# Will this change to a Trainium2 kernel pass its check?

The kernel runs 3 model parts in a row (ditxl, bertb, codegen350) on the 8 cores of one Trainium2 chip. It is written with Tile and Bass and kept as a source tree under src/, which a build step joins into one file. The check builds it, runs it in the instruction-level simulator with the race detector on, and compares the outputs with a reference. The source before the change passes.

## The change

~~~diff
--- a/src/bertb/layer.py
+++ b/src/bertb/layer.py
@@ -18,9 +18,10 @@
     ditxl.y_send(c)
     qkv.residual(c)
     proj.pool(c)
+    mlp.pool(c)
     prep.turn(c, c.pool, 0, c.s.ct_pool)
     prep.twice(c)
-    mlp.pool(c)
+    mlp.y_send(c)
     c.pool.wait_ge(c.s.tx, SENDS * c.pool.remote_dma_broadcast_local_sem_inc)
     prep.clear(c)
     qkv.pe(c)
@@ -29,9 +30,8 @@
     proj.pe(c)
     mlp.up_pe(c)
     mlp.down_pe(c)
-    prep.keys_pe(c, range(6))
     mlp.columns_pe(c)
-    prep.keys_pe(c, range(6, prep.FILLS))
+    prep.keys_pe(c, range(prep.FILLS))
     warm(c, 6, c.a["ck"][:, 0, :, :].rearrange("p h f -> p (h f)"), bank=6)
     preload(c, AF.Exp)
     for m in range(6):
@@ -43,7 +43,7 @@
     steps(c, DVE, {"S": attn.max_dve, "T": attn.turn_dve, "X": attn.mix_dve})
     proj.dve(c)
     mlp.up_dve(c)
+    mlp.dve(c)
     prep.turn(c, c.dve, 1, c.s.ct_dve)
-    mlp.dve(c)
     prep.keys_out(c, prep.ON_DVE)
 
--- a/src/bertb/mlp.py
+++ b/src/bertb/mlp.py
@@ -63,8 +63,9 @@
     norms.rstd(c, a["brstd"][:], a["bmv"][:, 1:2], EPS).then_inc(s.b_pool, 1)
     g.wait_ge(s.bd_dve, 5)
     exchange.gather(c, a["bxT3_all"][:], a["bxT3"][:], s.rx_x3)
-    g.wait_ge(s.rx_x3, exchange.PER_SEND)
-    exchange.gather_rows(c, y_all(c)[:, :], a["by"][:], s.rx_y1)
+def y_send(c):
+    c.pool.wait_ge(c.s.rx_x3, exchange.PER_SEND)
+    exchange.gather_rows(c, y_all(c)[:, :], c.a["by"][:], c.s.rx_y1)
 def y_all(c):
     return c.a.dram("by_dram", (T, D), BF)
 
~~~

## Review

The change moves mlp.pool before prep.turn on the Pool queue, splits y_send out, moves prep.keys_pe behind mlp.columns_pe, and swaps mlp.dve with prep.turn on DVE. What is the full order of each engine in layer.py?

~~~text
$ cat -n src/bertb/layer.py | sed -n '1,70p'
1	from concourse import mybir
2	from src.common.blocks import preload, warm
3	from src.common.order import steps
4	from src.bertb import attn, loads, mlp, proj, qkv
5	from src.codegen350 import loads as codegen, prep
6	from src.ditxl import mlp as ditxl
7	AF = mybir.ActivationFunctionType
8	SENDS = 15
9	PE = "S0 S1 S2 S3 T0 S4 T1 S5 T2 X0 T3 T4 T5 X1"
10	DVE = "S0 S1 S2 T0 S3 T1 S4 T2 S5 T3 X0 T4 T5 X1"
11	def run(c):
12	    loads.vectors(c)
13	    qkv.values_sp(c)
14	    loads.late(c)
15	    codegen.run(c)
16	    codegen.late(c)
17	    qkv.pool(c)
18	    ditxl.y_send(c)
19	    qkv.residual(c)
20	    proj.pool(c)
21	    prep.turn(c, c.pool, 0, c.s.ct_pool)
22	    prep.twice(c)
23	    mlp.pool(c)
24	    c.pool.wait_ge(c.s.tx, SENDS * c.pool.remote_dma_broadcast_local_sem_inc)
25	    prep.clear(c)
26	    qkv.pe(c)
27	    warm(c, 8, c.a["bw_qkv"][:, 0, 0, 0:512])
28	    steps(c, PE, {"S": attn.scores_pe, "T": attn.turn_pe, "X": attn.mix_pe})
29	    proj.pe(c)
30	    mlp.up_pe(c)
31	    mlp.down_pe(c)
32	    prep.keys_pe(c, range(6))
33	    mlp.columns_pe(c)
34	    prep.keys_pe(c, range(6, prep.FILLS))
35	    warm(c, 6, c.a["ck"][:, 0, :, :].rearrange("p h f -> p (h f)"), bank=6)
36	    preload(c, AF.Exp)
37	    for m in range(6):
38	        attn.exp_act(c, m)
39	    preload(c, AF.Gelu_apprx_tanh)
40	    mlp.up_act(c)
41	    prep.keys_out(c, (0, 1, 2, 3, 4, 5, 6, 8, 10))
42	    qkv.dve(c)
43	    steps(c, DVE, {"S": attn.max_dve, "T": attn.turn_dve, "X": attn.mix_dve})
44	    proj.dve(c)
45	    mlp.up_dve(c)
46	    prep.turn(c, c.dve, 1, c.s.ct_dve)
47	    mlp.dve(c)
48	    prep.keys_out(c, prep.ON_DVE)
~~~

The change edits mlp.py around line 63 by splitting the second gather into y_send. Which waits and increments do the functions of mlp.py hold on each engine?

~~~text
$ cat -n src/bertb/mlp.py | sed -n '1,80p'
1	from concourse import mybir
2	from src.common import exchange, norms
3	from src.common.arena import BF
4	from src.common.blocks import by_tiles, transposes
5	from src.common.stream import landed
6	from src.bertb import proj
7	from src.bertb.config import D, EPS, HM, KT, MY_T, T
8	from src.bertb.loads import AT, parts
9	ALU, AF = mybir.AluOpType, mybir.ActivationFunctionType
10	WIDE = 8 * MY_T
11	OUT = ((6, slice(0, MY_T)), (7, slice(64, 64 + MY_T)))
12	def up_pe(c):
13	    for i in parts("up"):
14	        c.pe.wait_ge(*landed(c, i))
15	    c.pe.wait_ge(c.s.bp_dve, 5)
16	    for i in range(3):
17	        outs = [c.a.bank(3 + i)[:, MY_T * m : MY_T * m + MY_T] for m in range(8)]
18	        w = lambda m, k: c.a["bw_up"][:, k, 128 * (8 * i + m) : 128 * (8 * i + m) + 128]
19	        by_tiles(c.nc, outs, w, lambda m, k: c.a["bx1T"][:, MY_T * k : MY_T * k + MY_T], KT).then_inc(c.s.bu_pe, 1)
20	def up_dve(c):
21	    for i in range(3):
22	        c.dve.wait_ge(c.s.bu_pe, i + 1)
23	        bias = c.a["cols2"][:, 8 * i : 8 * i + 8].unsqueeze(2).to_broadcast([128, 8, MY_T])
24	        ps = c.a.bank(3 + i)[:, 0:WIDE]
25	        c.dve.tensor_tensor(ps.rearrange("p (m t) -> p m t", m=8), ps.rearrange("p (m t) -> p m t", m=8), bias, ALU.add).then_inc(c.s.bu_dve, 1)
26	def up_act(c):
27	    for i in range(3):
28	        c.act.wait_ge(c.s.bu_dve, i + 1)
29	        c.act.activation(c.a["bhidT"][:, WIDE * i : WIDE * i + WIDE], c.a.bank(3 + i)[:, 0:WIDE], AF.Gelu_apprx_tanh).then_inc(c.s.bu_act, 1)
30	def down_pe(c):
31	    for i in parts("down"):
32	        c.pe.wait_ge(*landed(c, i))
33	    c.pe.wait_ge(c.s.bu_act, 3)
34	    lhsTs = [c.a["bhidT"][:, MY_T * m : MY_T * m + MY_T] for m in range(HM)]
35	    proj.two_chunks(c, lhsTs, [c.a["bw_down"][:, m, :] for m in range(HM)], OUT).then_inc(c.s.bd_pe, 1)
36	def columns_pe(c):
37	    c.pe.wait_ge(c.s.bd_dve, 4)
38	    ins = [c.a["bxn"][:, 128 * k : 128 * k + 128] for k in range(KT)]
39	    transposes(c.nc, c.a.bank16(0)[:, 0 : KT * MY_T], ins, c.a["id_b"]).then_inc(c.s.bd_pe, 1)
40	def dve(c):
41	    a, s, v = c.a, c.s, c.dve
42	    v.wait_ge(s.bd_pe, 1)
43	    v.wait_ge(s.b_pool, 4)
44	    proj.add_rows(c, OUT, s.bd_dve, 1)
45	    for n in ("bgm", "bbm"):
46	        v.wait_ge(*landed(c, AT[n]))
47	    v.drain()
48	    v.scalar_tensor_tensor(a["bt"][:], a["bx1"][:], a["bmv"][:, 0:1], a["bgm"][:], op0=ALU.subtract, op1=ALU.mult)
49	    v.wait_ge(s.b_pool, 5)
50	    v.drain()
51	    v.scalar_tensor_tensor(a["by"][:], a["bt"][:], a["brstd"][:], a["bbm"][:], op0=ALU.mult, op1=ALU.add).then_inc(s.bd_dve, 1)
52	    v.drain()
53	    norms.stats(c.nc, a["by"][:], 256, a["bst"][:], a["bmv"][:], again=(0,)).then_inc(s.bd_dve, 1)
54	    v.wait_ge(s.b_pool, 6)
55	    norms.shift_scale(c.nc, a["bxn"][:], a["by"][:], a["bmv"][:, 0:1], a["brstd"][:]).then_inc(s.bd_dve, 1)
56	    v.wait_ge(s.bd_pe, 2)
57	    v.tensor_copy(a["bxT3"][:], a.bank16(0)[:, 0 : KT * MY_T]).then_inc(s.bd_dve, 1)
58	def pool(c):
59	    a, s, g = c.a, c.s, c.pool
60	    g.wait_ge(s.bd_dve, 1)
61	    norms.rstd(c, a["brstd"][:], a["bmv"][:, 1:2], EPS).then_inc(s.b_pool, 1)
62	    g.wait_ge(s.bd_dve, 3)
63	    norms.rstd(c, a["brstd"][:], a["bmv"][:, 1:2], EPS).then_inc(s.b_pool, 1)
64	    g.wait_ge(s.bd_dve, 5)
65	    exchange.gather(c, a["bxT3_all"][:], a["bxT3"][:], s.rx_x3)
66	    g.wait_ge(s.rx_x3, exchange.PER_SEND)
67	    exchange.gather_rows(c, y_all(c)[:, :], a["by"][:], s.rx_y1)
68	def y_all(c):
69	    return c.a.dram("by_dram", (T, D), BF)
~~~

The last results gave the engine orders in layer.py lines 11 to 48, with prep imported from codegen350, and the bd_dve and b_pool counts in mlp.py. Hazards to decide: keys_pe against bank 0 of columns_pe, scratch of turn, exchange ordering, tx count. What do prep.turn, twice, clear, keys_pe and keys_out wait on and touch?

~~~text
$ cat -n src/codegen350/prep.py | sed -n '1,80p'
1	from concourse import mybir
2	from src.common.blocks import transposes
3	from src.common.stream import landed
4	from src.codegen350.config import I, J, TURNED
5	from src.codegen350.loads import AT
6	ALU = mybir.AluOpType
7	FILLS = TURNED // 8
8	BANKS = (1, 2, 3, 4)
9	ON_DVE = (7, 9, 11)
10	def turn(c, engine, which, sem):
11	    a = c.a
12	    for n in ("cos", "sin", "wk" if which else "wq"):
13	        engine.wait_ge(*landed(c, AT[n]))
14	    engine.wait_ge(c.s.bu_pe, 3)
15	    w = a["cw"][:, which].rearrange("p k (h e) -> p (k h) e", h=2)[:, :, 0:32].rearrange("p n (i two) -> p n i two", two=2)
16	    even, odd = w[:, :, :, 0], w[:, :, :, 1]
17	    cos, sin = (a[t][:].unsqueeze(1).to_broadcast([128, 16, 16]) for t in ("ccos", "csin"))
18	    t = a["crot"][:, :, 16 * which : 16 * which + 16]
19	    for i, (x, y) in enumerate(((even, cos), (odd, sin), (odd, cos), (even, sin))):
20	        engine.tensor_tensor(t[:, i], x, y, ALU.mult)
21	    engine.drain()
22	    engine.tensor_tensor(even, t[:, 0], t[:, 1], ALU.subtract)
23	    engine.tensor_tensor(odd, t[:, 2], t[:, 3], ALU.add).then_inc(sem, 1)
24	def twice(c):
25	    c.pool.drain()
26	    for h in (0, 1):
27	        for s in (0, 1):
28	            last = c.pool.tensor_copy(c.a["cwq2"][:, h, :, 64 * s : 64 * s + 64], c.a["cw"][:, 0, :, 64 * h : 64 * h + 64])
29	    last.then_inc(c.s.ct_pool, 1)
30	def clear(c):
31	    for t in ("cqb", "cpb", "cprod"):
32	        last = c.pool.memset(c.a[t][:], 0.0)
33	    last.then_inc(c.s.ct_pool, 1)
34	def done_with(c, n):
35	    return (c.s.ck_dve, ON_DVE.index(n) + 1) if n in ON_DVE else (c.s.ck_act, n + 1 - sum(m < n for m in ON_DVE))
36	def keys_pe(c, fills):
37	    for n in fills:
38	        if n == 0:
39	            for j in range(J):
40	                c.pe.wait_ge(*landed(c, AT[f"k{j}"]))
41	            c.pe.wait_ge(c.s.bu_act, 3)
42	        if n >= 4:
43	            c.pe.wait_ge(*done_with(c, n - 4))
44	        units = [divmod(u, 2) for u in range(8 * n, 8 * n + 8)]
45	        ins = [c.a["ck"][:, g % I, g // I, 128 * pair : 128 * pair + 128] for g, pair in units]
46	        transposes(c.nc, c.a.bank16(BANKS[n % 4]), ins, c.a["id_b"]).then_inc(c.s.ck_pe, 1)
47	def keys_out(c, fills):
48	    for n in fills:
49	        on_dve = n in ON_DVE
50	        (c.dve if on_dve else c.act).wait_ge(c.s.ck_pe, n + 1)
51	        out = c.a["ckT"][:, 8 * n : 8 * n + 8, :].rearrange("p g s -> p (g s)")
52	        (c.dve.tensor_copy if on_dve else c.act.copy)(out, c.a.bank16(BANKS[n % 4])).then_inc(c.s.ck_dve if on_dve else c.s.ck_act, 1)
~~~

The engine orders name ct_pool and ct_dve for the turns, and mlp.py names rx_x3 and rx_y1. Where in src are these semaphores and the names of the key preparation counted and waited on?

~~~text
$ grep -rnE 'ct_pool|ct_dve|rx_x3|rx_y1|\bck_|s\.tx\b|ct_' src
src/ditxl/layer.py:36:    c.pool.wait_ge(c.s.tx, SENDS * c.pool.remote_dma_broadcast_local_sem_inc)
src/schedule.py:17:    late = [(c.s.rx_y, PER_SHARED, "dy_dram"), (c.s.rx_y1, PER_SHARED, "by_dram")]
src/common/order.py:22:        self.__dict__["tc"] = tc
src/common/order.py:24:        self.__dict__[name] = self.tc.alloc_semaphore(f"k_{name}", fresh=name.startswith("rx"))
src/common/order.py:25:        return self.__dict__[name]
src/common/exchange.py:4:    return c.pool.remote_dma_broadcast_einops(out, src, rx, c.s.tx, **how)
src/bertb/layer.py:21:    prep.turn(c, c.pool, 0, c.s.ct_pool)
src/bertb/layer.py:24:    c.pool.wait_ge(c.s.tx, SENDS * c.pool.remote_dma_broadcast_local_sem_inc)
src/bertb/layer.py:46:    prep.turn(c, c.dve, 1, c.s.ct_dve)
src/bertb/mlp.py:65:    exchange.gather(c, a["bxT3_all"][:], a["bxT3"][:], s.rx_x3)
src/bertb/mlp.py:66:    g.wait_ge(s.rx_x3, exchange.PER_SEND)
src/bertb/mlp.py:67:    exchange.gather_rows(c, y_all(c)[:, :], a["by"][:], s.rx_y1)
src/codegen350/layer.py:11:    c.pool.wait_ge(c.s.tx, SENDS * c.pool.remote_dma_broadcast_local_sem_inc)
src/codegen350/attn.py:16:    pe.wait_ge(c.s.ck_act, FILLS - len(ON_DVE))
src/codegen350/attn.py:17:    pe.wait_ge(c.s.ck_dve, len(ON_DVE))
src/codegen350/loads.py:26:    c.sp.wait_ge(c.s.rx_x3, PER_SEND)
src/codegen350/loads.py:32:    c.sp.wait_ge(c.s.rx_y1, PER_SHARED)
src/codegen350/qkv.py:13:    engine.wait_ge(c.s.rx_x3, PER_SEND)
src/codegen350/qkv.py:26:    pe.wait_ge(c.s.ct_pool, 2)
src/codegen350/qkv.py:27:    pe.wait_ge(c.s.ct_dve, 1)
src/codegen350/qkv.py:44:    v.wait_ge(c.s.ct_pool, 3)
src/codegen350/prep.py:29:    last.then_inc(c.s.ct_pool, 1)
src/codegen350/prep.py:33:    last.then_inc(c.s.ct_pool, 1)
src/codegen350/prep.py:35:    return (c.s.ck_dve, ON_DVE.index(n) + 1) if n in ON_DVE else (c.s.ck_act, n + 1 - sum(m < n for m in ON_DVE))
src/codegen350/prep.py:46:        transposes(c.nc, c.a.bank16(BANKS[n % 4]), ins, c.a["id_b"]).then_inc(c.s.ck_pe, 1)
src/codegen350/prep.py:50:        (c.dve if on_dve else c.act).wait_ge(c.s.ck_pe, n + 1)
src/codegen350/prep.py:52:        (c.dve.tensor_copy if on_dve else c.act.copy)(out, c.a.bank16(BANKS[n % 4])).then_inc(c.s.ck_dve if on_dve else c.s.ck_act, 1)
~~~

The mlp.py lines name bxT3_all, bxT3, by, bxn, bt, bst, bmv and brstd. Where in src are these placed, and where else are they read or written?

~~~text
$ grep -rnE 'bxT3|"by"|"bxn"|"bt"|"bst"|"bmv"|"brstd"|by_dram|y_all' src
src/ditxl/mlp.py:101:def y_all(c):
src/ditxl/mlp.py:105:    exchange.gather_rows(c, y_all(c)[:, :], c.a["dy"][:], c.s.rx_y)
src/schedule.py:17:    late = [(c.s.rx_y, PER_SHARED, "dy_dram"), (c.s.rx_y1, PER_SHARED, "by_dram")]
src/schedule.py:25:    nc.sync.dma_start(out=outs[1][:, :], in_=a.made["by_dram"][:, :])
src/bertb/proj.py:34:    transposes(c.nc, a.bank16(1)[:, 0 : KT * MY_T], [a["bxn"][:, 128 * k : 128 * k + 128] for k in range(KT)], a["id_b"]).then_inc(s.bp_pe, 1)
src/bertb/proj.py:41:    norms.stats(c.nc, a["bx1"][:], CHUNK, a["bst"][:], a["bmv"][:]).then_inc(sem, count)
src/bertb/proj.py:51:    norms.shift_scale(c.nc, a["bxn"][:], a["bx1"][:], a["bmv"][:, 0:1], a["brstd"][:]).then_inc(s.bp_dve, 1)
src/bertb/proj.py:61:    norms.rstd(c, a["brstd"][:], a["bmv"][:, 1:2], EPS).then_inc(s.b_pool, 1)
src/bertb/proj.py:64:    norms.shift_scale_on(g, a["bx1"][:], a["bx1"][:], a["bmv"][:, 0:1], a["brstd"][:])
src/bertb/proj.py:65:    for other, op in (("bga", ALU.mult), ("bt", ALU.add)):
src/bertb/mlp.py:38:    ins = [c.a["bxn"][:, 128 * k : 128 * k + 128] for k in range(KT)]
src/bertb/mlp.py:48:    v.scalar_tensor_tensor(a["bt"][:], a["bx1"][:], a["bmv"][:, 0:1], a["bgm"][:], op0=ALU.subtract, op1=ALU.mult)
src/bertb/mlp.py:51:    v.scalar_tensor_tensor(a["by"][:], a["bt"][:], a["brstd"][:], a["bbm"][:], op0=ALU.mult, op1=ALU.add).then_inc(s.bd_dve, 1)
src/bertb/mlp.py:53:    norms.stats(c.nc, a["by"][:], 256, a["bst"][:], a["bmv"][:], again=(0,)).then_inc(s.bd_dve, 1)
src/bertb/mlp.py:55:    norms.shift_scale(c.nc, a["bxn"][:], a["by"][:], a["bmv"][:, 0:1], a["brstd"][:]).then_inc(s.bd_dve, 1)
src/bertb/mlp.py:57:    v.tensor_copy(a["bxT3"][:], a.bank16(0)[:, 0 : KT * MY_T]).then_inc(s.bd_dve, 1)
src/bertb/mlp.py:61:    norms.rstd(c, a["brstd"][:], a["bmv"][:, 1:2], EPS).then_inc(s.b_pool, 1)
src/bertb/mlp.py:63:    norms.rstd(c, a["brstd"][:], a["bmv"][:, 1:2], EPS).then_inc(s.b_pool, 1)
src/bertb/mlp.py:65:    exchange.gather(c, a["bxT3_all"][:], a["bxT3"][:], s.rx_x3)
src/bertb/mlp.py:67:    exchange.gather_rows(c, y_all(c)[:, :], a["by"][:], s.rx_y1)
src/bertb/mlp.py:68:def y_all(c):
src/bertb/mlp.py:69:    return c.a.dram("by_dram", (T, D), BF)
src/bertb/plan.py:8:    "r4": [[("bxT3_all", (128, 8, KT * MY_T), BF)]],
src/bertb/plan.py:18:        ("bx1", (MY_T, D), F32), ("bt", (MY_T, D), F32), ("bxn", (MY_T, D), BF), ("bx1T", (128, KT * MY_T), BF), ("bhidT", (128, HM * MY_T), BF),
src/bertb/plan.py:19:        ("bst", (MY_T, 24), F32), ("bmv", (MY_T, 2), F32), ("brstd", (MY_T, 1), F32),
src/bertb/plan.py:21:        ("by", (MY_T, D), BF), ("bxT3", (128, KT * MY_T), BF),
src/bertb/qkv.py:71:    g.tensor_tensor(a["bt"][:], a["bba"][:], a["bbd"][:], ALU.add)
src/codegen350/plan.py:7:    "r4": [[("bxT3_stays", (128, 2304), BF), ("crows", (B, 768), BF), ("cbd", (B, D), BF)]],
src/codegen350/loads.py:1:from src.bertb.mlp import y_all
src/codegen350/loads.py:33:    c.sp.dma_start(out=c.a["crows"][:], in_=y_all(c)[288:384, :]).then_inc(c.s.cx_in, 16)
src/codegen350/qkv.py:17:        out, src = c.a["chT"][:, k, :].rearrange("p (r t) -> p r t", r=2), c.a["bxT3_all"][:, 6:8, at : at + HALF]
~~~

prep.turn was shown to wait on loads and bu_pe 3 only, and keys_pe to use banks 1 to 4. Placement decides the scratch of turn. Where do bxT3_all, by, bxT3, brstd, bmv and the weights of bertb lie?

~~~text
$ cat -n src/bertb/plan.py | sed -n '1,60p'
1	from src.common.arena import BF, F32
2	from src.bertb.config import D, E, HEADS, HM, KT, MY_T
3	VECTORS = ("bbv", "bbo", "bga", "bba", "bbd", "bgm", "bbm")
4	PLAN = {
5	    "r1": [[("bw_up", (128, KT, HM * 128), BF)]],
6	    "r2": [[("bw_qkv", (128, 3, KT, D), BF)]],
7	    "r3": [[("bw_o", (128, KT, D), BF)]],
8	    "r4": [[("bxT3_all", (128, 8, KT * MY_T), BF)]],
9	    "r6": [[("bw_down", (128, HM, D), BF)]],
10	    "kt": [[
11	        ("bkT_all", (128, 8, KT * MY_T), BF), ("bv_all", (128, 3, HEADS, E + 1), BF),
12	        ("bp", (128, 6, 384), BF), ("bpT", (128, 6, 384), BF), ("bmix", (MY_T, D), BF),
13	    ]],
14	    "act": [[
15	        ("dy_stays", (128, 1152), BF),
16	        ("bxT", (128, KT * MY_T), BF), ("bqT", (128, KT, 64), BF), ("bkT", (128, KT * MY_T), BF), ("bv", (MY_T, HEADS, E + 1), BF),
17	        ("bnmax", (128, 6), F32), ("brinv", (MY_T, HEADS), F32), ("bmixT", (128, KT * MY_T), BF),
18	        ("bx1", (MY_T, D), F32), ("bt", (MY_T, D), F32), ("bxn", (MY_T, D), BF), ("bx1T", (128, KT * MY_T), BF), ("bhidT", (128, HM * MY_T), BF),
19	        ("bst", (MY_T, 24), F32), ("bmv", (MY_T, 2), F32), ("brstd", (MY_T, 1), F32),
20	        *((n, (MY_T, D), BF) for n in VECTORS),
21	        ("by", (MY_T, D), BF), ("bxT3", (128, KT * MY_T), BF),
22	    ]],
23	}
~~~

codegen350/plan.py line 7 was shown to place crows and cbd in region r4 after bxT3_stays. Where do crot, cw, cwq2, ck, ckT, cqb, cpb and cprod lie, and with which neighbours?

~~~text
$ cat -n src/codegen350/plan.py | sed -n '1,60p'
1	from src.codegen350.config import B, D, GROUPS, HM, I, J, KT, TURNED
2	from src.common.arena import BF, F32
3	PLAN = {
4	    "r1": [[("ckT", (128, TURNED, 128), BF), ("crot", (128, 4, 32, 16), F32), ("cwq2", (128, 2, KT, 128), BF)]],
5	    "r2": [[("ck", (128, I, 2, 256), BF)]],
6	    "r3": [[("cw", (128, 3, KT, 128), BF), ("ccos", (128, 16), BF), ("csin", (128, 16), BF)]],
7	    "r4": [[("bxT3_stays", (128, 2304), BF), ("crows", (B, 768), BF), ("cbd", (B, D), BF)]],
8	    "r5": [[("cw_up", (128, KT, 512), BF), ("cw_down", (128, HM, D), BF), ("cw_o", (128, 2, D), BF)]],
9	    "r6": [[("cv", (128, I, 2, 256), BF)]],
10	    "act": [[
11	        ("chT", (128, KT, B), BF), 
12	        ("cqb", (128, 2, J, I, 2), BF), ("cprod", (128, J, 2, I), F32), ("cs", (128, GROUPS, 4), F32),
13	        ("cnmax", (GROUPS, J), F32), ("cnew", (GROUPS, J), F32), ("csum", (GROUPS, J), F32), ("crinv", (GROUPS, J), F32),
14	        ("cp", (GROUPS, 4, J, 32), BF), ("cpb", (128, 2, 2, J, GROUPS), BF), ("cnew_rows", (GROUPS, J, I), F32),
15	        ("cnew_v", (128, B), F32), ("cvn", (128, B), F32), ("cmixT", (128, 2, B), BF), ("chidT", (128, HM, B), BF), ("cpart", (B, 8, 128), BF),
16	        ("crecv", (B, 8, 128), BF), ("cslice", (B, 128), F32), ("call", (B, 8, 128), F32), 
17	        ("cx", (B, D), F32), ("cy", (B, D), BF),
18	    ]],
19	}
~~~

codegen350/loads.py lines 26 and 32 were shown to wait on rx_x3 and rx_y1. Which loads stand before and after these waits on the SP queue, and into which tiles?

~~~text
$ cat -n src/codegen350/loads.py | sed -n '1,60p'
1	from src.bertb.mlp import y_all
2	from src.common.exchange import PER_SEND, PER_SHARED
3	from src.common.stream import issue, issue_parts, names
4	from src.bertb.loads import LOADS as BEFORE
5	from src.codegen350.config import B, I, J
6	NAMES = ["cos", "sin", "wq", "wk", "wv", "k0", "k1", "k2", "k3", *names("up", 2), *names("down", 2), "bd", "o0", "o1", "v0", "v1", "v2", "v3"]
7	AT = {n: BEFORE + i for i, n in enumerate(NAMES)}
8	LOADS = BEFORE + len(NAMES)
9	def cache(c, name, out, past):
10	    for j in range(J):
11	        src = past[I * j : I * j + I].rearrange("b h (p s) e -> p (b h) (s e)", s=4)
12	        issue(c, AT[f"{name}{j}"], out[32 * j : 32 * j + 32].rearrange("p i h f -> p (i h) f"), src)
13	def run(c):
14	    a, x, s = c.a, c.x, c.s
15	    c.sp.wait_ge(s.bp_pe, 3)
16	    for n in ("cos", "sin"):
17	        issue(c, AT[n], a[f"c{n}"][:], x[f"codegen350_{n}"][0, :].partition_broadcast(128))
18	    for i, n in enumerate("qkv"):
19	        issue(c, AT[f"w{n}"], a["cw"][:, i, :, :], x[f"codegen350_w_{n}"][:, :].rearrange("(k p) c -> p k c", p=128))
20	    cache(c, "k", a["ck"], x["codegen350_k_past"])
21	    for n in ("up", "down"):
22	        issue_parts(c, AT, n, 2, a[f"cw_{n}"][:], x[f"codegen350_w_{n}"][:, :].rearrange("(k p) c -> p k c", p=128))
23	    issue(c, AT["bd"], a["cbd"][:], x["codegen350_b_down"][:].partition_broadcast(B))
24	def late(c):
25	    c.sp.wait_ge(c.s.bd_pe, 1)
26	    c.sp.wait_ge(c.s.rx_x3, PER_SEND)
27	    for i in (0, 1):
28	        src = c.x["codegen350_w_o"][:, :].rearrange("(h e) c -> e h c", h=2)
29	        issue(c, AT[f"o{i}"], c.a["cw_o"][64 * i : 64 * i + 64, :, :], src)
30	    cache(c, "v", c.a["cv"], c.x["codegen350_v_past"])
31	def rows(c):
32	    c.sp.wait_ge(c.s.rx_y1, PER_SHARED)
33	    c.sp.dma_start(out=c.a["crows"][:], in_=y_all(c)[288:384, :]).then_inc(c.s.cx_in, 16)
~~~

codegen350/qkv.py lines 13 to 44 were shown to wait on rx_x3, ct_pool 2, ct_dve 1 and ct_pool 3. Which tiles do these readers take after those waits?

~~~text
$ cat -n src/codegen350/qkv.py | sed -n '1,70p'
1	from concourse import mybir
2	from src.common.exchange import PER_SEND
3	from src.common.stream import landed
4	from src.codegen350.config import B, COL_B, COL_G, HALF, J, KT, SCALE, XT
5	from src.codegen350.loads import AT
6	ALU, AF = mybir.AluOpType, mybir.ActivationFunctionType
7	def heads(ps):
8	    return ps[:, 0 : 2 * B].rearrange("p (h b) -> p h b", h=2)
9	def by_block(ap):
10	    return ap.rearrange("p (j i) -> p j i", j=J)
11	def rows(c, ks, on_act):
12	    engine = c.act if on_act else c.dve
13	    engine.wait_ge(c.s.rx_x3, PER_SEND)
14	    for k in ks:
15	        at = HALF * (k % XT)
16	        g, b = (c.a["cols"][:, col + k : col + k + 1] for col in (COL_G, COL_B))
17	        out, src = c.a["chT"][:, k, :].rearrange("p (r t) -> p r t", r=2), c.a["bxT3_all"][:, 6:8, at : at + HALF]
18	        if on_act:
19	            last = c.act.activation(out, src, AF.Identity, bias=b, scale=g)
20	        else:
21	            last = c.dve.tensor_scalar(out, src, g, b, op0=ALU.mult, op1=ALU.add)
22	    last.then_inc(c.s.cj_act if on_act else c.s.cj_dve, 1)
23	def pe(c):
24	    a, pe = c.a, c.pe
25	    pe.wait_ge(*landed(c, AT["wv"]))
26	    pe.wait_ge(c.s.ct_pool, 2)
27	    pe.wait_ge(c.s.ct_dve, 1)
28	    pe.wait_ge(c.s.cj_dve, 1)
29	    pe.wait_ge(c.s.cj_act, 1)
30	    q, kn, vn = heads(a.bank(0)), a.bank(5)[:, 0:B], a.bank(6)[:, 0:B]
31	    for k in range(KT):
32	        for out, w, opens in (
33	            (q[:, 0, :], a["cwq2"][:, 0, k, :], True),
34	            (kn, a["cw"][:, 1, k, :], True),
35	            (q[:, 1, :], a["cwq2"][:, 1, k, :], False),
36	            (vn, a["cw"][:, 2, k, :], True),
37	        ):
38	            last = pe.matmul(out, w, a["chT"][:, k, :], start=opens and k == 0, stop=k == KT - 1, skip_group_check=True)
39	    last.then_inc(c.s.cj_pe, 1)
40	def dve(c):
41	    a, v = c.a, c.dve
42	    q, kn = heads(a.bank(0)), a.bank(5)[:, 0:B]
43	    v.wait_ge(c.s.cj_pe, 1)
44	    v.wait_ge(c.s.ct_pool, 3)
45	    for s in (0, 1):
46	        at = slice(64 * s, 64 * s + 64)
47	        last = v.tensor_scalar(a["cqb"][at, :, :, :, s], q[at].rearrange("p h (j i) -> p h j i", j=J), SCALE, None, op0=ALU.mult)
48	    last.then_inc(c.s.cj_dve, 1)
49	    v.drain()
50	    for s in (0, 1):
51	        at = slice(64 * s, 64 * s + 64)
52	        last = v.tensor_tensor(a["cprod"][at, :, s, :], by_block(kn[at]), a["cqb"][at, s, :, :, s], ALU.mult)
53	    last.then_inc(c.s.cj_dve, 1)
54	def act(c):
55	    c.act.wait_ge(c.s.cj_pe, 1)
56	    c.act.copy(c.a["cvn"][:], c.a.bank(6)[:, 0:B]).then_inc(c.s.cj_act, 1)
~~~

proj.py was shown to hold bp_pe, bp_dve and b_pool increments at lines 34 to 64. In which order do Pool, PE and DVE there set the counts that the moved code waits on?

~~~text
$ cat -n src/bertb/proj.py | sed -n '1,75p'
1	from concourse import mybir
2	from src.common import norms
3	from src.common.blocks import transposes, warm
4	from src.common.stream import landed
5	from src.bertb.config import CHUNK, COL_BA, COL_GA, EPS, KT, MY_T
6	from src.bertb.loads import AT, parts
7	ALU = mybir.AluOpType
8	HALF = 3 * MY_T
9	OUT = ((7, slice(0, MY_T)), (0, slice(64, 64 + MY_T)))
10	def at(n):
11	    return slice(CHUNK * n, CHUNK * n + CHUNK)
12	def two_chunks(c, lhsTs, rhss, outs):
13	    n_k = len(lhsTs)
14	    for k, (l, r) in enumerate(zip(lhsTs, rhss)):
15	        for n in (0, 1):
16	            bank, rows = outs[n]
17	            last = c.pe.matmul(c.a.bank(bank)[rows, 0:CHUNK], l, r[:, at(n)], start=k == 0, stop=k == n_k - 1)
18	    return last
19	def pe(c):
20	    a, s = c.a, c.s
21	    for half in (0, 1):
22	        c.pe.wait_ge(s.bm_dve, half + 1)
23	        ins = [a["bmix"][:, 128 * k : 128 * k + 128] for k in range(3 * half, 3 * half + 3)]
24	        transposes(c.nc, a.bank16(5 + half)[:, 0:HALF], ins, a["id_b"]).then_inc(s.bp_pe, 1)
25	    for i in parts("o"):
26	        c.pe.wait_ge(*landed(c, i))
27	    c.pe.wait_ge(s.bp_dve, 2)
28	    lhsTs = [a["bmixT"][:, MY_T * k : MY_T * k + MY_T] for k in range(KT)]
29	    two_chunks(c, lhsTs, [a["bw_o"][:, k, :] for k in range(KT)], OUT).then_inc(s.bp_pe, 1)
30	    for i in parts("up"):
31	        c.pe.wait_ge(*landed(c, i))
32	    warm(c, 12, a["bw_up"][:, 0, 0:512], bank=2)
33	    c.pe.wait_ge(s.bp_dve, 4)
34	    transposes(c.nc, a.bank16(1)[:, 0 : KT * MY_T], [a["bxn"][:, 128 * k : 128 * k + 128] for k in range(KT)], a["id_b"]).then_inc(s.bp_pe, 1)
35	def add_rows(c, outs, sem, count):
36	    v, a = c.dve, c.a
37	    for n in (0, 1):
38	        bank, rows = outs[n]
39	        v.tensor_tensor(a["bx1"][:, at(n)], a.bank(bank)[rows, 0:CHUNK], a["bx1"][:, at(n)], ALU.add)
40	    v.drain()
41	    norms.stats(c.nc, a["bx1"][:], CHUNK, a["bst"][:], a["bmv"][:]).then_inc(sem, count)
42	def dve(c):
43	    a, s, v = c.a, c.s, c.dve
44	    for half in (0, 1):
45	        v.wait_ge(s.bp_pe, half + 1)
46	        v.tensor_copy(a["bmixT"][:, HALF * half : HALF * half + HALF], a.bank16(5 + half)[:, 0:HALF]).then_inc(s.bp_dve, 1)
47	    v.wait_ge(s.bp_pe, 3)
48	    v.wait_ge(s.b_pool, 2)
49	    add_rows(c, OUT, s.bp_dve, 1)
50	    v.wait_ge(s.b_pool, 3)
51	    norms.shift_scale(c.nc, a["bxn"][:], a["bx1"][:], a["bmv"][:, 0:1], a["brstd"][:]).then_inc(s.bp_dve, 1)
52	    v.wait_ge(s.bp_pe, 4)
53	    for k in range(KT):
54	        t = slice(MY_T * k, MY_T * k + MY_T)
55	        g, b = (a["cols"][:, col + k : col + k + 1] for col in (COL_GA, COL_BA))
56	        last = v.tensor_scalar(a["bx1T"][:, t], a.bank16(1)[:, t], g, b, op0=ALU.mult, op1=ALU.add)
57	    last.then_inc(s.bp_dve, 1)
58	def pool(c):
59	    g, a, s = c.pool, c.a, c.s
60	    g.wait_ge(s.bp_dve, 3)
61	    norms.rstd(c, a["brstd"][:], a["bmv"][:, 1:2], EPS).then_inc(s.b_pool, 1)
62	    g.wait_ge(s.bp_dve, 4)
63	    g.drain()
64	    norms.shift_scale_on(g, a["bx1"][:], a["bx1"][:], a["bmv"][:, 0:1], a["brstd"][:])
65	    for other, op in (("bga", ALU.mult), ("bt", ALU.add)):
66	        g.drain()
67	        last = g.tensor_tensor(a["bx1"][:], a["bx1"][:], a[other][:], op)
68	    last.then_inc(s.b_pool, 1)
~~~

mlp.py lines 61 and 63 call norms.rstd on Pool, and lines 53 and 55 call stats and shift_scale on DVE. Do these use scratch tiles or drains that the turn supplied before?

~~~text
$ cat -n src/common/norms.py | sed -n '1,16p'
1	from concourse import mybir
2	ALU = mybir.AluOpType
3	def stats(nc, rows, chunk, st, mv, again=()):
4	    n = rows.shape[-1] // chunk
5	    for i, c in enumerate([*range(n), *again]):
6	        nc.vector.bn_stats(st[:, 6 * i : 6 * i + 6], rows[:, c * chunk : (c + 1) * chunk])
7	    nc.vector.drain()
8	    return nc.vector.bn_aggr(mv, st[:, : 6 * (n + len(again))])
9	def rstd(c, out, var, eps):
10	    c.pool.tensor_scalar(out, var, eps, None, op0=ALU.add)
11	    c.pool.drain()
12	    return c.pool.tensor_tensor(out, out, c.a["mhalf"][: out.shape[0], 0 : out.shape[-1]], ALU.pow)
13	def shift_scale(nc, out, rows, mean, scale):
14	    return shift_scale_on(nc.vector, out, rows, mean, scale)
15	def shift_scale_on(engine, out, rows, mean, scale):
16	    return engine.tensor_scalar(out, rows, mean, scale, op0=ALU.subtract, op1=ALU.mult)
~~~

ditxl/mlp.py line 105 sends dy on Pool before the bxT3 and by sends of mlp.pool, all counted on tx. Which sends and tx waits exist over all of src, so that 15 can be checked?

~~~text
$ grep -rnE 'exchange\.(gather|gather_rows|all_to_all|send)|SENDS|rx_k\b|y_send' src
src/ditxl/proj.py:87:        exchange.gather(c, c.a["dh2_all"][:, :, at], c.a["dh2T"][:, at], rx)
src/ditxl/layer.py:8:SENDS = 10
src/ditxl/layer.py:36:    c.pool.wait_ge(c.s.tx, SENDS * c.pool.remote_dma_broadcast_local_sem_inc)
src/ditxl/mlp.py:67:        exchange.send(c, c.a["drecv"][:, :, at(ORDER[i])], c.a["dsend"][:, :, at(ORDER[i])], rx, rearrange="R (S p) t f -> S (p t) R f")
src/ditxl/mlp.py:103:def y_send(c):
src/ditxl/mlp.py:105:    exchange.gather_rows(c, y_all(c)[:, :], c.a["dy"][:], c.s.rx_y)
src/ditxl/attn.py:65:    exchange.all_to_all(c, c.a["dmix_all"][:, :, at], c.a["dmix"][:, :, at], c.s.rx_mix)
src/ditxl/mod.py:46:    exchange.gather(c, c.a["dmod_all"][:], c.a["dmod_part"][:, 0:18], c.s.rx_mod)
src/ditxl/mod.py:73:    exchange.gather(c, c.a["dmod_all2"][:], c.a["dmod_part"][:, 18:54], c.s.rx_mod2)
src/bertb/layer.py:8:SENDS = 15
src/bertb/layer.py:18:    ditxl.y_send(c)
src/bertb/layer.py:24:    c.pool.wait_ge(c.s.tx, SENDS * c.pool.remote_dma_broadcast_local_sem_inc)
src/bertb/mlp.py:65:    exchange.gather(c, a["bxT3_all"][:], a["bxT3"][:], s.rx_x3)
src/bertb/mlp.py:67:    exchange.gather_rows(c, y_all(c)[:, :], a["by"][:], s.rx_y1)
src/bertb/attn.py:10:        c.pe.wait_ge(c.s.rx_k, exchange.PER_SEND)
src/bertb/loads.py:24:    c.sp.wait_ge(c.s.rx_k, PER_SEND)
src/bertb/qkv.py:61:    exchange.gather(c, a["bkT_all"][:], a["bkT"][:], s.rx_k)
src/bertb/qkv.py:64:    exchange.gather_rows(c, v_all(c)[:, :], a["bv"][:].rearrange("p h e -> p (h e)"), s.rx_v)
src/bertb/qkv.py:65:    g.wait_ge(s.rx_k, exchange.PER_SEND)
src/codegen350/layer.py:5:SENDS = 17
src/codegen350/layer.py:11:    c.pool.wait_ge(c.s.tx, SENDS * c.pool.remote_dma_broadcast_local_sem_inc)
src/codegen350/mlp.py:68:    exchange.all_to_all(c, c.a["crecv"][:], c.a["cpart"][:], c.s.rx_part)
src/codegen350/mlp.py:71:    exchange.gather(c, c.a["call"][:], c.a["cslice"][:], c.s.rx_sum)
~~~

The grep of src shows five sends in bertb (bkT, bv, dy, bxT3, by) after ditxl's SENDS of 10, which makes 15. Does the changed kernel pass the check?

## Verdict

1. Change: Pool sends bxT3 before its turn and by after twice; DVE turns after mlp.dve; PE does columns_pe before every key fill.
2. Deadlock: columns_pe waits bd_dve 4, set in mlp.dve from bd_pe 1 and b_pool 4 to 6 (mlp.py 42 to 63). None of these waits on keys or turns. Fill 11 waits ck_dve 1; DVE copies fill 7 after mlp.dve and turn, which wait on no key fill. SP issues cos, sin, wq and wk before late's rx_x3 wait. Closed.
3. PSUM: columns_pe uses bank 0, keys banks 1 to 4; bu_act 3 and bp_dve 5 precede the fills. warm still writes bank 6 after bd_dve 4. Closed.
4. SBUF: crot and cwq2 lie in r1 over bw_up, guarded by bu_pe 3 inside turn; cw lies in r3, by and bxT3 in act. clear still follows the bd_dve 5 and tx waits. Closed.
5. Counts: ct_pool keeps turn, twice, clear; b_pool and bd_dve keep their order; tx is 10 + 5 = 15. Closed.
6. Drains: add_rows has its own drain before stats, rstd its own, twice its own. Readers wait ct_pool 2 and ct_dve 1 (qkv.py 26, 27). Closed.
7. Heaviest risk: an order that the early turns or keys gave rx_x3. Its printed waits stand before the send of by, before reads of bxT3_all, and before the loads of cw_o and cv, with bd_pe 1 for cv over bw_down. Left open: the section boundary in Tile and the older tenant of r4, whose source was not read; both likely unaffected.

Forecast: passes.

## The check

~~~text
tile_stack_ditxl_bertb_codegen350.py: 37 modules, 1661 lines
Relative error of output 0 in the simulator: 2.482e-03
Relative error of output 1 in the simulator: 4.500e-03
Relative error of output 2 in the simulator: 6.049e-03
1 passed
~~~

## What the pass rests on

The check answered the question with a pass: errors are 2.482e-03, 4.500e-03 and 6.049e-03 for outputs 0 to 2. Six key fills no longer stand between down_pe and columns_pe, so PE order gives no delay there. Does the race detector report bxn when the bd_dve 4 wait of columns_pe is removed?

In the changed kernel columns_pe follows down_pe directly on PE, so the wait on bd_dve 4 is what holds its transposes of bxn back until DVE has written bxn by shift_scale in mlp.dve (mlp.py line 55). DVE starts mlp.dve after bd_pe 1, which PE gives just before columns_pe. Without the wait nothing printed orders the PE read of bxn against that DVE write, so the race detector should stop the run with a race between the transposes and the write.

~~~diff
--- a/src/bertb/mlp.py
+++ b/src/bertb/mlp.py
@@ -34,7 +34,6 @@
     lhsTs = [c.a["bhidT"][:, MY_T * m : MY_T * m + MY_T] for m in range(HM)]
     proj.two_chunks(c, lhsTs, [c.a["bw_down"][:, m, :] for m in range(HM)], OUT).then_inc(c.s.bd_pe, 1)
 def columns_pe(c):
-    c.pe.wait_ge(c.s.bd_dve, 4)
     ins = [c.a["bxn"][:, 128 * k : 128 * k + 128] for k in range(KT)]
     transposes(c.nc, c.a.bank16(0)[:, 0 : KT * MY_T], ins, c.a["id_b"]).then_inc(c.s.bd_pe, 1)
 def dve(c):
~~~

The build should pass; the run should stop with a data race on bxn between the PE transpose in columns_pe and the DVE write of shift_scale in mlp.dve, likely named RaceCondition.

~~~text
tile_stack_ditxl_bertb_codegen350.py: 37 modules, 1660 lines
E   concourse.bass_interp.WorkerRaceCondition: Worker process crashed during simulation: 1 (exit code 1), 2 (exit code 1), 3 (exit code 1), 4 (exit code 1), 5 (exit code 1), 6 (exit code 1), 7 (exit code 1), 8 (exit code 1)
E   Worker 1 raised bass_rust.RaceCondition: Single-core race (core 0)
E   WRITE(timed_kernel/bxn_2067) without proper synchronization with prior op READ(timed_kernel/bxn_2067) which is PE instruction #1191, but this WRITE is only synchronized with PE instructions through #1190.
E   Prior Instruction I-2282 :  PE Matmult out=[dt.bfloat16@psum_set:[[8192, 128], [1, 48]]] in=[dt.bfloat16@timed_kernel/id_b_210_set:[[128, 48], [1, 48]], dt.bfloat16@timed_kernel/bxn_2067_set:[[768, 48], [1, 128]]] start_tensor_calc=True stop_tensor_calc=True is_transpose=True tile_size=(64, 128) tile_position=(0, 0)  layer=timed_kernel
E   Current Instruction I-2541 : DVE TensorScalarPtr wait:S[k_b_pool]>=6 out=[dt.bfloat16@timed_kernel/bxn_2067_set:[[768, 48], [1, 768]]] in=[dt.bfloat16@timed_kernel/by_1821_set:[[768, 48], [1, 768]], dt.float32@timed_kernel/bmv_1779_set:[[2, 48], [1, 1]], dt.float32@timed_kernel/brstd_1778_set:[[1, 48], [1, 1]]] op0=AluOpType.subtract reverse0=False op1=AluOpType.mult reverse1=False apply_transpose=False is_tensor_scalar_addr=False is_scalar_tensor_tensor=False is_tensor_tensor_scan=False negate_second_output=False  update:S[k_bd_dve]++1 layer=timed_kernel
E   Prior READ AP: PhysicalAccessPattern(ap=[[768, 48], [1, 128]], offset=0, dtype=dt.bfloat16, dynamic_ap_info=None, memref='timed_kernel/bxn_2067', memsetref='timed_kernel/bxn_2067_set', shape_register=None, bass_ap=None)
E   Current WRITE AP: PhysicalAccessPattern(ap=[[768, 48], [1, 768]], offset=0, dtype=dt.bfloat16, dynamic_ap_info=None, memref='timed_kernel/bxn_2067', memsetref='timed_kernel/bxn_2067_set', shape_register=None, bass_ap=None)
E   Shadow view of prior READ:1590
E   Shadow view of current WRITE:1589
E   Prior Instruction Traceback:
E     File "test_sim_stack_ditxl_bertb_codegen350.py", line 1161, in test_tile_stack_ditxl_bertb_codegen350
E       _rtest()
E     File "test_sim_stack_ditxl_bertb_codegen350.py", line 867, in test_tile_stack_ditxl_bertb_codegen350
E       _ret = tile_stack_ditxl_bertb_codegen350_kernel(tc, ins, outs)
E     File "src/main.py:7, in tile_stack_ditxl_bertb_codegen350_kernel
E       schedule__program(tc, ins, outs)
E     File "src/schedule.py:19, in schedule__program
E       bertb_layer__run(c)
E     File "src/bertb/layer.py:33, in bertb_layer__run
E       bertb_mlp__columns_pe(c)
E     File "src/bertb/mlp.py:38, in bertb_mlp__columns_pe
E       common_blocks__transposes(c.nc, c.a.bank16(0)[:, 0 : bertb_config__KT * bertb_config__MY_T], ins, c.a["id_b"]).then_inc(c.s.bd_pe, 1)
E     File "src/common/blocks.py:6, in common_blocks__transposes
E       last = nc.tensor.transpose(out[: t.shape[-1], at : at + k], t, identity[:k, :k])
E   Current Instruction Traceback:
E     File "test_sim_stack_ditxl_bertb_codegen350.py", line 1161, in test_tile_stack_ditxl_bertb_codegen350
E       _rtest()
E     File "test_sim_stack_ditxl_bertb_codegen350.py", line 867, in test_tile_stack_ditxl_bertb_codegen350
E       _ret = tile_stack_ditxl_bertb_codegen350_kernel(tc, ins, outs)
E     File "src/main.py:7, in tile_stack_ditxl_bertb_codegen350_kernel
E       schedule__program(tc, ins, outs)
E     File "src/schedule.py:19, in schedule__program
E       bertb_layer__run(c)
E     File "src/bertb/layer.py:46, in bertb_layer__run
E       bertb_mlp__dve(c)
E     File "src/bertb/mlp.py:54, in bertb_mlp__dve
E       common_norms__shift_scale(c.nc, a["bxn"][:], a["by"][:], a["bmv"][:, 0:1], a["brstd"][:]).then_inc(s.bd_dve, 1)
E     File "src/common/norms.py:14, in common_norms__shift_scale
E       return common_norms__shift_scale_on(nc.vector, out, rows, mean, scale)
E     File "src/common/norms.py:16, in common_norms__shift_scale_on
E       return engine.tensor_scalar(out, rows, mean, scale, op0=common_norms__ALU.subtract, op1=common_norms__ALU.mult)
E   caused by RuntimeError: in instruction I-2541: OpDebugInfo(OpDebugInfoData { op_name: None, tensorizer_id: None, filename: Some("tile_stack_ditxl_bertb_codegen350.py"), lineno: Some(417), bass_funcname: Some("common_norms__shift_scale_on"), kernel_name: Some("test_tile_stack_ditxl_bertb_codegen350:timed_kernel"), 
E   (The other workers' errors are in this exception's `raised`, and on stderr.)
1 failed
~~~

## Why

In the changed src/bertb/layer.py, columns_pe follows down_pe directly on PE. In src/bertb/mlp.py it still waits for bd_dve 4, the count that DVE reaches in mlp.dve when shift_scale has written bxn. The changed kernel passed. With that one wait removed, worker 1 raised RaceCondition: the DVE write of bxn was not synchronized with the PE transpose that reads it. This run bears out the wait for this pair alone; no run isolates the moved turns, the Pool order with y_send or the regrouped key fills. In these runs, the read of bxn in columns_pe held with the bd_dve 4 wait both before and after six key fills moved behind it, and raced in the moved order without that wait.

Read before the verdict: src/bertb/layer.py:1-70, src/bertb/mlp.py:1-80, src/codegen350/prep.py:1-80, src/bertb/plan.py:1-60, src/codegen350/plan.py:1-60, src/codegen350/loads.py:1-60, src/codegen350/qkv.py:1-70, src/bertb/proj.py:1-75, src/common/norms.py:1-16.
